# Will this change to a Trainium2 kernel pass its check?

The kernel runs 3 model parts in a row (ast, owsm, falcon3) on the 8 cores of one Trainium2 chip. It is written with Tile and Bass and kept as a source tree under src/, which a build step joins into one file. The check builds it, runs it in the instruction-level simulator with the race detector on, and compares the outputs with a reference. The source before the change passes.

## The change

~~~diff
--- a/src/ast/attend.py
+++ b/src/ast/attend.py
@@ -4,7 +4,7 @@
 from src.common.attention import Pipeline, Tile
 ALU = mybir.AluOpType
 def sent(a):
-    return a["send"][:, :, 0:80].rearrange("p s (b t) -> p s b t", b=2)
+    return a["send"][:, 0:640].rearrange("p (s b t) -> p s b t", s=8, b=2)
 def got(a):
     return a["recv"][:, 0:640].rearrange("p (b c) -> p b c", b=2)
 def run(s, l, ready, relayed):
@@ -22,7 +22,7 @@
         out = sent(a)[rows, :, h // 2, :]
         done.append(s.dve.step(nc.vector.tensor_scalar(out, mixed[rows, 0:Q].rearrange("p (c t) -> p c t", c=8), project.bias(s, project.VA + h // 2, rows), None, ALU.add)))
         return done[-1]
-    Pipeline(s, tiles, finish).run({1: lambda: s.pe.wait(*project.values(s, relayed))})
+    Pipeline(s, tiles, finish).run({1: lambda: s.pe.wait(*project.values(s, l, relayed))})
     arrived, free = s.exchange.scatter(f"scatter_a{l}", got(a), sent(a), "R p s b t -> s p b (R t)", [done[-1]])
     s.free.give("send", free)
     return arrived
--- a/src/ast/config.py
+++ b/src/ast/config.py
@@ -3,6 +3,6 @@
 Q_TILES = ((0, 107), (107, 107), (214, 106))
 EXCHANGES = ["gather_a0", "scatter_a0", "gather_a1", "scatter_a1", "y0"]
 TURN_BANKS, OUT_BANKS, UP_BANKS, BIAS_BANK, WARM_BANK = (4, 5), (0, 1), (2, 3, 6, 7), 7, 6
-WARM_NORM, WARM_GATHER, WARM_SCATTER, WARM_FEED = 14, 20, 12, 8
+WARM_NORM, WARM_GATHER, WARM_SCATTER, WARM_FEED = 14, 18, 8, 7
 HOLDS = [("load", "a0oA"), ("load", "a0down1"), ("used", "a0up5"), ("used", "a1up5")]
 
--- a/src/ast/feed.py
+++ b/src/ast/feed.py
@@ -8,7 +8,7 @@
 def run(s, l, after, meanwhile):
     nc, a = s.nc, s.a
     for i, b in enumerate(UP_BANKS):
-        hidden.open_bank(s, b, f"a{l}b_up", 128 * TILES * i, TILES, s.rows.pick(f"a{l}b_up", T))
+        hidden.open_bank(s, b, f"a{l}b_up", 128 * TILES * i, TILES, lambda lo: s.rows.pick(f"a{l}b_up", T, lo))
     warm.keep(s, TURN_BANKS[0], WARM_FEED)
     ready = norm.feed_forward(s, l, [after])
     meanwhile()
--- a/src/ast/norm.py
+++ b/src/ast/norm.py
@@ -17,7 +17,7 @@
         line.wait(mark)
         marks.append(line.step(copy(out, ps)))
         s.free.give(TURN_BANKS[i], marks[i])
-    got, sent = s.exchange.gather(f"gather_a{l}", a["hall"][:, :, 0:KT * T], a["xmine"][:, 0:KT * T], "R p f -> S p R f", marks)
+    got, sent = s.exchange.gather(f"gather_a{l}", a["hall"][:], a["xmine"][:, 0:KT * T], "R p f -> S p R f", marks)
     s.free.give("xmine", sent)
     return got
 def feed_forward(s, l, after):
--- a/src/ast/plan.py
+++ b/src/ast/plan.py
@@ -14,10 +14,14 @@
         down = ins["ast_w_down"][l].rearrange("(i k p) n -> p i k n", p=128, k=4)
         out += [Piece(f"a{l}down{i}", [128, 4, D], [(ALL, down[:, i])]) for i in range(6)]
     return out
-def rows(ins, r):
-    def both(n):
-        return [f"a{l}b_{n}" for l in range(LAYERS)], ins["ast_b_" + n][:, :]
-    return [(r, [(*both("up"), FF)]), (r + 2, [(*both(n), k) for n, k in (("q", 192), ("k", 192), ("v", 192), ("o", D), ("down", D))])]
+def names(n):
+    return [f"a{l}b_{n}" for l in range(LAYERS)]
+def rows(ins):
+    up = ins["ast_b_up"][:, :].rearrange("l (r f) -> (l r) f", f=1024)
+    return [(0, names("up"), FF // 1024, up, 0), (6, names("o"), 1, ins["ast_b_o"][:, :], 0), (8, names("down"), 1, ins["ast_b_down"][:, :], 0)]
+def projection_rows(ins):
+    return [(0, names(n), 1, ins["ast_b_" + n][:, :], 192 * i) for i, n in enumerate("qkv")]
 def columns(ins):
     return [([f"a{l}{n}" for l in range(LAYERS)], ins["ast_" + n][:, :].rearrange("l (k f) -> (l k) f", f=128)) for n in ("g_a", "b_a", "g_m", "b_m")]
+BIAS16 = ("a0b_a", LAYERS * KT)
 
--- a/src/ast/project.py
+++ b/src/ast/project.py
@@ -11,13 +11,13 @@
     w = s.stream.get(f"a{l}qkv", s.pe, s.dve)
     norm_bias = [s.cols[0].col16(f"a{l}b_a", k) for k in range(KT)]
     columns = [(f"a{l}b_{n}", lo, [w[:, k, PART[n] + lo:PART[n] + lo + 128] for k in range(KT)], norm_bias) for n, lo in COLUMNS.values()]
-    _, biases = fold.bias_columns(s, BIAS_BANK, 0, columns, [s.rows.ready(), s.cols[0].ready])
-    return fold.gains(s, s.a["wfold"], w, [s.cols[0].col(f"a{l}g_a", k) for k in range(KT)], [s.cols[0].ready]), biases
+    used, biases = fold.bias_columns(s, BIAS_BANK, 0, columns, [s.qrows.ready(), s.cols[0].ready])
+    return fold.gains(s, w, w, [s.cols[0].col(f"a{l}g_a", k) for k in range(KT)], [used]), biases
 def bias(s, c, rows=slice(0, 128)):
     return s.a["biases"][rows, c:c + 1]
 def keys_and_queries(s, l, got, folded, biases):
-    nc, a, pe, w = s.nc, s.a, s.pe, s.a["wfold"]
-    hall = a["hall"][:, :, 0:KT * T].rearrange("p c (k t) -> p c k t", k=KT)
+    nc, a, pe, w = s.nc, s.a, s.pe, s.stream.get(f"a{l}qkv")
+    hall = a["hall"][:].rearrange("p c (k t) -> p c k t", k=KT)
     warm.keep(s, WARM_BANK, WARM_GATHER)
     pe.wait(folded, got)
     half = bass.ds((s.core(pe) % 2) * HALF, HALF)
@@ -45,17 +45,16 @@
             done = s.dve.step(nc.vector.tensor_scalar(out, a.bank(qb, Q)[rows], bias(s, (QA, QB)[block], rows), 0.125, ALU.add, ALU.mult))
         marks.append((copied, done))
         s.free.give(qb, done)
-    s.stream.done(f"a{l}qkv", pe.last())
     return marks
 def relay(s, got):
     nc, a = s.nc, s.a
     s.pool.wait(got)
     for i in range(2):
-        src = a["hall"][:, 4 * i:4 * i + 4, 0:KT * T].rearrange("p c (k t) -> p k c t", k=KT)
+        src = a["hall"][:, 4 * i:4 * i + 4].rearrange("p c (k t) -> p k c t", k=KT)
         mark = s.pool.step(nc.gpsimd.tensor_copy(a["hallk"][:].rearrange("p k (c t) -> p k c t", c=C)[:, :, 4 * i:4 * i + 4], src))
     return mark
-def values(s, relayed):
-    nc, a, pe, w = s.nc, s.a, s.pe, s.a["wfold"]
+def values(s, l, relayed):
+    nc, a, pe, w = s.nc, s.a, s.pe, s.stream.get(f"a{l}qkv")
     pe.wait(relayed)
     marks = []
     for i, (b, n) in enumerate(((6, 2), (7, 2), (6, 1))):
@@ -68,5 +67,6 @@
         line.wait(pe.step(mm))
         marks.append(line.step(copy(a["v"][:, 2 * i:2 * i + n, :].rearrange("p j c -> p (j c)"), a.bank(b, 192 * n))))
         s.free.give(b, marks[-1])
+    s.stream.done(f"a{l}qkv", pe.last())
     return marks
 
--- a/src/common/arena.py
+++ b/src/common/arena.py
@@ -14,29 +14,31 @@
         at += size(shape, dtype)
     return out, at
 FIXED, AT = plan([
-    ("ident", [P, P], BF), ("flip", [P, P], BF), ("cols", [P, 384], F32), ("cols16", [P, 384], BF), ("stage", [P, 3, P], BF), ("zeros", [P, 512], BF), ("rows", [P, 3072], BF), ("stats", [P, 64], F32),
-    ("small", [P, 64], F32), ("biases", [P, 16], F32), ("x", [P, 1024], F32), ("y_bf", [P, 1024], BF), ("xhat", [P, 1024], BF),
-    ("xmine", [P, 8 * T], BF), ("hmine", [P, 8, T], BF), ("hall", [P, C, 8 * T], BF), ("send", [P, C, 84], BF), ("recv", [P, C * 84], BF),
-    ("hidt", [P, 24, T], BF),
+    ("ident", [P, P], BF), ("flip", [P, P], BF), ("cols", [P, 384], F32), ("cols16", [P, 32], BF), ("rows", [P, 1024], BF), ("qrows", [P, 640], BF),
+    ("stats", [P, 64], F32), ("small", [P, 64], F32), ("biases", [P, 16], F32), ("x", [P, 1024], F32), ("y_bf", [P, 1024], BF),
+    ("xhat", [P, 1024], BF), ("xmine", [P, 8 * T], BF), ("hmine", [P, 8, T], BF), ("hall", [P, C, 6 * T], BF), ("send", [P, 672], BF),
+    ("recv", [P, C * 84], BF), ("hidt", [P, 24, T], BF), ("spare", [P, 128], BF),
 ], BASE)
 ATTEND, ATTEND_END = plan([
-    ("hallk", [P, 6, C * T], BF), ("wfold", [P, 6, 576], BF), ("qt", [P, 2, 640], BF), ("kt", [P, 2, 640], BF),
-    ("v", [P, 5, 192], BF), ("prob", [P, 3, 640], BF), ("probt", [P, 3, 5, P], BF),
+    ("hallk", [P, 6, C * T], BF), ("qt", [P, 2, 640], BF), ("kt", [P, 2, 640], BF), ("v", [P, 5, 192], BF), ("prob", [P, 3, 640], BF), ("probt", [P, 2, 5, P], BF),
 ], AT)
 OWSM, OWSM_END = plan([
-    ("hloc", [P, 8, T], BF), ("aext", [P, 8, 82], BF), ("u32", [P, 1024], F32), ("uext", [P, 8, 86], BF),
-    ("edge", [P, 2, 40], BF), ("edges", [P, 10, 2, 40], BF), ("gated", [P, 8, 82], BF), ("pair", [P, 16, 82], BF),
-    ("merged", [P, 16, T], BF), ("hankel", [P, 2, 1152], BF), ("taps", [P, 40, P], BF), ("mtaps", [P, 48, P], BF),
-    ("valid", [P, 96], BF), ("pick", [P, 2, 96], BF), ("mixn", [P, 672], BF),
+    ("hloc", [P, 8, T], BF), ("aext", [P, 8, 82], BF), ("uext", [P, 8, 86], BF), ("edge", [P, 2, 40], BF), ("edges", [P, 10, 2, 40], BF),
+    ("valid", [P, 96], BF), ("pick", [P, 2, 96], BF), ("gated", [P, 8, 82], BF), ("pair", [P, 16, 82], BF), ("merged", [P, 16, T], BF),
+    ("taps", [P, 40, P], BF), ("mtaps", [P, 48, P], BF),
 ], ATTEND_END)
-SETUP, _ = plan([("raw", [P, 2, P], F32)], FIXED["hidt"][0])
-FALCON, FALCON_END = plan([
-    ("fh", [P, 16, 96], BF), ("fsilu", [P, 2, 384], F32), ("fhid", [P, 8, 96], BF), ("fpart", [P, 2048], BF),
-    ("fgot", [P, C, 256], BF), ("fres", [P, 256], BF), ("ffin", [P, 256], BF), ("fout", [P, C, 256], BF),
-], ATTEND["hallk"][0])
-assert FALCON_END <= ATTEND_END
+OVER = [
+    plan([("raw", [P, 2, P], F32)], FIXED["hidt"][0]), plan([("u32", [P, 1024], F32)], FIXED["hidt"][0]),
+    plan([("mixn", [P, 672], BF)], FIXED["send"][0]), plan([("hankel", [P, 2, 1152], BF)], OWSM["pair"][0]),
+    plan([("stage", [P, 3, P], BF)], OWSM["gated"][0]),
+    plan([("fall", [P, C, 8 * T], BF), ("fh", [P, 16, 96], BF), ("fsilu", [P, 2, 384], F32), ("fhid", [P, 8, 96], BF)], ATTEND["hallk"][0]),
+    plan([("fpart", [P, 2048], BF), ("fgot", [P, C, 256], BF), ("fres", [P, 256], BF), ("ffin", [P, 256], BF), ("fout", [P, C, 256], BF)], OWSM["taps"][0]),
+]
 RING = OWSM_END
-PLAN = FIXED | ATTEND | OWSM | SETUP | FALCON
+PLAN = FIXED | ATTEND | OWSM
+for over, _ in OVER:
+    PLAN = PLAN | over
+assert FIXED["hidt"][0] + size([P, 1024], F32) <= AT and OVER[5][1] <= ATTEND_END and OVER[6][1] <= OWSM_END
 class Arena:
     def __init__(self, tc):
         self.nc = tc.nc
--- a/src/common/attention.py
+++ b/src/common/attention.py
@@ -45,9 +45,9 @@
             mm = nc.tensor.transpose(out[:, j, :], self.prob(t)[:, 128 * j:128 * j + 128], s.a["ident"][0:n, 0:n])
         self.turned[t] = s.pe.step(mm)
         line = s.dve if t % 3 == 2 else s.act
-        line.wait(self.turned[t], *([self.mixed[t - 3]] if t >= 3 else []))
+        line.wait(self.turned[t], *([self.mixed[t - 2]] if t >= 2 else []))
         copy = nc.scalar.copy if line is s.act else nc.vector.tensor_copy
-        self.copied[t] = line.step(copy(s.a["probt"][:, t % 3, :, 0:n], out))
+        self.copied[t] = line.step(copy(s.a["probt"][:, t % 2, :, 0:n], out))
         s.free.give(b, self.copied[t])
     def mix(self, t):
         s, nc, x = self.s, self.nc, self.tiles[t]
@@ -56,7 +56,7 @@
             s.free.take(s.pe, of=[b])
         s.pe.wait(self.copied[t])
         for j in range(5):
-            mm = nc.tensor.matmul(s.a.bank(b, 512)[:, x.at:x.at + x.nq], x.v(j), s.a["probt"][:, t % 3, j, 0:x.nq], start=j == 0, stop=j == 4)
+            mm = nc.tensor.matmul(s.a.bank(b, 512)[:, x.at:x.at + x.nq], x.v(j), s.a["probt"][:, t % 2, j, 0:x.nq], start=j == 0, stop=j == 4)
         self.mixed[t] = s.pe.step(mm)
         if t + 1 == len(self.tiles) or self.tiles[t + 1].group != x.group:
             s.free.give(b, self.finish(x.group, s.a.bank(b, 512), self.mixed[t]))
--- a/src/common/fold.py
+++ b/src/common/fold.py
@@ -6,7 +6,7 @@
     s.free.take(pe, of=[bank])
     ps = s.a.bank(bank, n)
     for i, (name, lo, tiles, norm_bias) in enumerate(columns):
-        nc.tensor.matmul(ps[:, i:i + 1], s.rows.row(name, lo, 128), s.rows.pick(name, 1), start=True, stop=False)
+        nc.tensor.matmul(ps[:, i:i + 1], s.qrows.row(name, lo, 128), s.qrows.pick(name, 1), start=True, stop=False)
         for k, w in enumerate(tiles):
             mm = nc.tensor.matmul(ps[:, i:i + 1], w, norm_bias[k], start=False, stop=k == len(tiles) - 1)
     used = pe.step(mm)
--- a/src/common/hidden.py
+++ b/src/common/hidden.py
@@ -2,7 +2,7 @@
 def open_bank(s, bank, bias, lo, tiles, pick, n=T):
     s.free.take(s.pe, of=[bank])
     for j in range(tiles):
-        s.nc.tensor.matmul(s.a.bank(bank, tiles * n)[:, n * j:n * j + n], s.rows.row(bias, lo + 128 * j, 128), pick, start=j == 0, stop=False, skip_group_check=True)
+        s.nc.tensor.matmul(s.a.bank(bank, tiles * n)[:, n * j:n * j + n], s.rows.row(bias, lo + 128 * j, 128), pick(lo + 128 * j), start=j == 0, stop=False, skip_group_check=True)
 def add_tiles(s, bank, tiles, weights, rhs, ready=None, n=T):
     out = s.a.bank(bank, tiles * n)
     for k, r in enumerate(rhs):
--- a/src/common/setup.py
+++ b/src/common/setup.py
@@ -14,9 +14,11 @@
     for c, eps in ((norm.EPS, 1e-5), (norm.EPS6, 1e-6)):
         s.act.wait(s.dve.step(nc.vector.memset(a["stats"][:, c:c + 1], eps)))
     s.ident = consts.identity(s)
-    s.pe.wait(consts.fill(s, s.dve, "zeros"), s.ident)
-    s.cols = [Columns(s, s.act, 0, ast_plan.columns(ins))]
-    s.rows = Rows(s, ast_plan.rows(ins, 0) + owsm_plan.rows(ins, 4), consts.fill(s, s.pool, "rows"))
+    s.pe.wait(s.ident)
+    s.cols = [Columns(s, s.act, 0, ast_plan.columns(ins), ast_plan.BIAS16)]
+    s.qrows = Rows(s, "qrows", s.act, ast_plan.projection_rows(ins) + owsm_plan.projection_rows(ins), consts.fill(s, s.dve, "qrows"))
+    s.rows = Rows(s, "rows", s.sp, ast_plan.rows(ins) + owsm_plan.rows(ins), consts.fill(s, s.pool, "rows"))
+    s.core(s.pe), s.core(s.pool)
     return x.all()
 def rest(s):
     nc, a, ins = s.nc, s.a, s.ins
@@ -25,6 +27,7 @@
     s.dve.wait(*[consts.fill(s, s.pool, n) for n in ("qt", "kt", "send")][-1:])
     s.act.wait(s.pool.last())
     s.flip = consts.flip(s)
-    s.cols += [Columns(s, s.sp, 1, owsm_plan.columns(ins) + owsm_plan.taps(ins)), Columns(s, s.sp, 2, owsm_plan.merge_taps(ins) + falcon_plan.columns(ins))]
+    s.core(s.sp)
+    s.cols += [Columns(s, s.sp, 1, owsm_plan.columns(ins) + owsm_plan.taps(ins), owsm_plan.BIAS16, 16), Columns(s, s.sp, 2, owsm_plan.merge_taps(ins) + falcon_plan.columns(ins))]
     s.positions = owsm_plan.positions(s)
 
--- a/src/common/vectors.py
+++ b/src/common/vectors.py
@@ -1,28 +1,26 @@
 from src.common.arena import P
 from src.common.order import Loads
 class Rows:
-    def __init__(self, s, table, zeroed):
-        self.s, self.where, self.loads = s, {}, Loads(s.tc, "rows")
-        s.sp.wait(zeroed)
-        for r, vectors in table:
-            at = 0
-            for names, src, n in vectors:
-                for i, name in enumerate(names):
-                    self.where[name] = (r + i, at)
-                self.loads.start(s.nc.sync.dma_start(out=s.a["rows"][r:r + len(names), at:at + n], in_=src))
-                at += n
+    def __init__(self, s, tile, line, table, zeroed):
+        self.s, self.tile, self.where, self.loads = s, s.a[tile], {}, Loads(s.tc, tile)
+        line.wait(zeroed)
+        for r, names, n, src, at in table:
+            for i, name in enumerate(names):
+                self.where[name] = (r + i * n, at)
+            self.loads.start(line.eng.dma_start(out=self.tile[r:r + n * len(names), at:at + src.shape[-1]], in_=src))
     def ready(self):
         return self.loads.all()
     def row(self, name, lo, n):
-        r, at = self.where[name]
-        return self.s.a["rows"][:, at + lo:at + lo + n]
-    def pick(self, name, n):
-        r = self.where[name][0]
+        at = self.where[name][1] + lo % 1024
+        assert at + n <= self.tile.shape[-1]
+        return self.tile[:, at:at + n]
+    def pick(self, name, n, lo=0):
+        r = self.where[name][0] + lo // 1024
         one = self.s.a["ident"][:, r:r + 1]
         return one if n == 1 else one.broadcast_to([P, n])
 class Columns:
-    def __init__(self, s, line, block, table):
-        self.s, self.where, self.block, self.loads = s, {}, block, Loads(s.tc, f"cols{block}")
+    def __init__(self, s, line, block, table, also16=(), at16=0):
+        self.s, self.where, self.block, self.loads, self.at16 = s, {}, block, Loads(s.tc, f"cols{block}"), at16
         self.rows = 0
         for names, src in table:
             k = src.shape[0]
@@ -31,6 +29,7 @@
             self.loads.start(line.eng.dma_start(out=s.a["stage"][self.rows:self.rows + k, block, :], in_=src))
             self.rows += k
         assert self.rows <= P
+        self.first16, self.n16 = (self.where[also16[0]], also16[1]) if also16 else (0, 0)
     def turn(self, ident, bank):
         s, n = self.s, self.rows
         out = s.a.bank_bf(bank, P)[:, 0:n]
@@ -38,13 +37,15 @@
         s.free.take(s.pe, of=[bank])
         s.dve.wait(s.pe.step(s.nc.tensor.transpose(out, s.a["stage"][0:n, self.block, :], s.a["ident"][0:n, 0:n])))
         at = slice(128 * self.block, 128 * self.block + n)
-        s.dve.step(s.nc.vector.tensor_copy(s.a["cols"][:, at], out))
-        self.ready = s.dve.step(s.nc.vector.tensor_copy(s.a["cols16"][:, at], out))
+        self.ready = s.dve.step(s.nc.vector.tensor_copy(s.a["cols"][:, at], out))
+        if self.n16:
+            lo = self.first16 - 128 * self.block
+            self.ready = s.dve.step(s.nc.vector.tensor_copy(s.a["cols16"][:, self.at16:self.at16 + self.n16], out[:, lo:lo + self.n16]))
         s.free.give(bank, self.ready)
     def col(self, name, k):
         at = self.where[name] + k
         return self.s.a["cols"][:, at:at + 1]
     def col16(self, name, k):
-        at = self.where[name] + k
+        at = self.where[name] + k - self.first16 + self.at16
         return self.s.a["cols16"][:, at:at + 1]
 
--- a/src/common/warm.py
+++ b/src/common/warm.py
@@ -1,7 +1,8 @@
 def keep(s, bank, n):
     s.free.take(s.pe, of=[bank])
-    zeros = s.a["zeros"]
+    s.pe.wait(s.rows.ready())
+    rows = s.a["rows"]
     for _ in range(n):
-        mm = s.nc.tensor.matmul(s.a.bank(bank, 512), zeros[:, 0:128], zeros[:, 0:512], start=True, stop=True)
+        mm = s.nc.tensor.matmul(s.a.bank(bank, 512), rows[:, 0:128], rows[:, 512:1024], start=True, stop=True)
     s.pe.step(mm)
 
--- a/src/falcon3/norm.py
+++ b/src/falcon3/norm.py
@@ -19,12 +19,12 @@
     s.dve.wait(mark)
     copied = s.dve.step(nc.vector.tensor_copy(a["xmine"][:].rearrange("p (t k) -> p t k", k=XT), ps.rearrange("p k t -> p t k")))
     s.free.give(TURN_BANKS[0], copied)
-    got, sent = s.exchange.gather("gather_f", a["hall"][:], a["xmine"][:], "R p f -> S p R f", [copied])
+    got, sent = s.exchange.gather("gather_f", a["fall"][:], a["xmine"][:], "R p f -> S p R f", [copied])
     s.free.give("xmine", sent)
     return got
 def gain(s, got):
     nc, a = s.nc, s.a
-    tokens = a["hall"][:].rearrange("p c (t k) -> p (c t) k", k=XT)[:, FIRST:FIRST + N, :]
+    tokens = a["fall"][:].rearrange("p c (t k) -> p (c t) k", k=XT)[:, FIRST:FIRST + N, :]
     assert FIRST + N == C * T
     marks = []
     for k in range(KT):
--- a/src/owsm/edges.py
+++ b/src/owsm/edges.py
@@ -7,7 +7,6 @@
 def clear(s):
     nc, g = s.nc, s.pool
     g.step(nc.gpsimd.memset(s.a["edges"][:], 0.0))
-    g.step(nc.gpsimd.memset(s.a["mixn"][:], 0.0))
     g.step(nc.gpsimd.memset(s.a["valid"][:], 1.0))
     return g.step(nc.gpsimd.memset(s.a["edge"][:], 1.0))
 def gather(s, ready, cleared):
--- a/src/owsm/local.py
+++ b/src/owsm/local.py
@@ -19,7 +19,7 @@
     out = []
     for i, b in enumerate(LOC_BANKS):
         w = s.stream.get(f"out{i}")
-        hidden.open_bank(s, b, "b_out", 512 * i, 4, a["pick"][:, 0, 0:WIN], WIN)
+        hidden.open_bank(s, b, "b_out", 512 * i, 4, lambda lo: a["pick"][:, 0, 0:WIN], WIN)
         s.pe.wait(*gated)
         mark = s.pe.step(hidden.add_tiles(s, b, 4, lambda k, m: w[:, k, 128 * m:128 * m + 128], [a["gated"][:, k, :] for k in range(KT)], n=WIN))
         s.stream.done(f"out{i}", mark)
--- a/src/owsm/mlp.py
+++ b/src/owsm/mlp.py
@@ -26,7 +26,7 @@
 def run(s, after):
     nc, a = s.nc, s.a
     for i, b in enumerate(UP_BANKS):
-        hidden.open_bank(s, b, "b_mup", 512 * i, 4, s.rows.pick("b_mup", T))
+        hidden.open_bank(s, b, "b_mup", 512 * i, 4, lambda lo: s.rows.pick("b_mup", T, lo))
     warm.keep(s, WARM_BANK, WARM_MLP)
     ready = normed(s, after)
     s.free.take(s.act, of=["hidt"])
--- a/src/owsm/norm.py
+++ b/src/owsm/norm.py
@@ -16,7 +16,7 @@
         line, copy = ((s.dve, nc.vector.tensor_copy), (s.act, nc.scalar.copy))[i]
         line.wait(mark)
         copied.append(line.step(copy(out, ps)))
-    got, sent = s.exchange.gather("gather_o", a["hall"][:, :, 0:XT * T], a["xmine"][:, 0:XT * T], "R p f -> S p R f", copied)
+    got, sent = s.exchange.gather("gather_o", a["hall"][:], a["xmine"][:, 0:XT * T], "R p f -> S p R f", copied)
     s.free.give("xmine", sent)
     marks = [None, None]
     for half, line in ((0, s.dve), (1, s.act)):
--- a/src/owsm/output.py
+++ b/src/owsm/output.py
@@ -5,7 +5,7 @@
     recv = a["recv"][:].rearrange("p (r t) -> p r t", r=8)[:, :, 0:WIN]
     out = []
     for i, b in enumerate(ATT_BANKS):
-        hidden.open_bank(s, b, "b_o", 512 * i, 4, a["pick"][:, 1, 0:WIN], WIN)
+        hidden.open_bank(s, b, "b_o", 512 * i, 4, lambda lo: a["pick"][:, 1, 0:WIN], WIN)
     s.pe.wait(arrived)
     for i, b in enumerate(ATT_BANKS):
         w = s.stream.get(f"oo{i}")
--- a/src/owsm/plan.py
+++ b/src/owsm/plan.py
@@ -15,11 +15,18 @@
     return (by_columns(ins, "in", "in", (2, 3, 0, 1)) + [Piece("oqkv", [128, 3, 8, 128], qkv)] + by_columns(ins, "out", "out", range(2))
             + by_columns(ins, "oo", "o", range(2)) + by_rows(ins, "merge", "merge", (2, 3, 0, 1)) + by_columns(ins, "mup", "mup", range(4))
             + by_rows(ins, "mdown", "mdown", range(4)))
-def rows(ins, r):
-    groups = ((("b_in", 2048), ("b_o", 1024)), (("b_mup", 2048), ("b_out", 1024)), (("b_merge", 1024), ("b_mdown", 1024), ("b_q", 128), ("b_k", 128), ("b_v", 128)))
-    return [(r + i, [([n], ins["owsm_" + n][:].rearrange("(o n) -> o n", o=1), k) for n, k in g]) for i, g in enumerate(groups)]
+def rows(ins):
+    out, r = [], 10
+    for n in ("in", "mup", "o", "out", "merge", "mdown"):
+        src = ins["owsm_b_" + n][:].rearrange("(r f) -> r f", f=1024)
+        out.append((r, ["b_" + n], src.shape[0], src, 0))
+        r += src.shape[0]
+    return out
+def projection_rows(ins):
+    return [(2, ["b_" + n], 1, ins["owsm_b_" + n][:].rearrange("(r f) -> r f", r=1), 128 * i) for i, n in enumerate("qkv")]
 def columns(ins):
     return [([n], ins["owsm_" + n][:].rearrange("(k f) -> k f", f=128)) for n in ("g_a", "b_a", "g_g", "b_g", "g_s", "b_s", "g_m", "b_m")]
+BIAS16 = ("b_a", 8)
 def taps(ins):
     return [([f"tap{j}" for j in range(TAPS)], ins["owsm_taps"][:, :].rearrange("j (k f) -> (j k) f", f=128))]
 def merge_taps(ins):
--- a/src/owsm/project.py
+++ b/src/owsm/project.py
@@ -5,36 +5,32 @@
 ALU, ACT = mybir.AluOpType, mybir.ActivationFunctionType
 Q, K, V = range(3)
 def prepare(s):
-    nc, v, w, out = s.nc, s.dve, s.stream.get("oqkv", s.pe, s.dve), s.a["wfold"]
+    nc, v, w = s.nc, s.dve, s.stream.get("oqkv", s.pe, s.dve)
     norm_bias = [s.cols[1].col16("b_a", k) for k in range(KT)]
-    _, biases = fold.bias_columns(s, BIAS_BANK, 0, [(f"b_{n}", 0, [w[:, i, k, :] for k in range(KT)], norm_bias) for i, n in enumerate("qkv")], [])
+    used, biases = fold.bias_columns(s, BIAS_BANK, 0, [(f"b_{n}", 0, [w[:, i, k, :] for k in range(KT)], norm_bias) for i, n in enumerate("qkv")], [])
     by_tile = w[:].rearrange("p n k f -> p k n f")
-    into = out[:, :, 0:384].rearrange("p k (n f) -> p k n f", n=3)
-    mark = fold.gains(s, into, by_tile, [s.cols[1].col("g_a", k) for k in range(XT)], [])
-    twins = s.a["hallk"][:, 0:KT - XT, 0:384].rearrange("p k (n f) -> p k n f", n=3)
-    v.wait(fold.gains(s, twins, by_tile[:, XT:KT], [s.cols[1].col("g_a", k) for k in range(XT, KT)], []))
-    mark = v.step(nc.vector.tensor_tensor(into[:, 0:KT - XT], into[:, 0:KT - XT], twins, ALU.add))
-    s.free.give("hallk", mark)
-    return mark, biases
+    v.wait(fold.gains(s, by_tile, by_tile, [s.cols[1].col("g_a", k) for k in range(KT)], [used]))
+    return v.step(nc.vector.tensor_tensor(by_tile[:, 0:KT - XT], by_tile[:, 0:KT - XT], by_tile[:, XT:KT], ALU.add)), biases
 def clear(s):
     g = s.pool
+    s.free.take(g, of=["send"])
+    g.step(s.nc.gpsimd.memset(s.a["mixn"][:], 0.0))
     for h in range(2):
         g.wait(g.last())
         g.step(s.nc.gpsimd.memset(s.a["qt"][64 - 64 * h:128 - 64 * h, h, :], 0.0))
     g.wait(g.last())
     return g.last()
 def keys_and_queries(s, got, folded, biases, cleared):
-    nc, a, pe, w = s.nc, s.a, s.pe, s.a["wfold"]
-    hall = a["hall"][:, :, 0:XT * T].rearrange("p c (k t) -> p c k t", k=XT)
+    nc, a, pe, w = s.nc, s.a, s.pe, s.stream.get("oqkv")
+    hall = a["hall"][:].rearrange("p c (k t) -> p c k t", k=XT)
     pe.wait(folded, got)
     done = {}
     for n, banks in ((K, (0, 1)), (Q, (2, 3))):
         for i, b in enumerate(banks):
             s.free.take(pe, of=[b])
             for k in range(XT):
-                mm = nc.tensor.matmul(a.bank(b, 320), w[:, k, 128 * n:128 * n + 128], hall[:, 4 * i:4 * i + 4, k, :], start=k == 0, stop=k == XT - 1)
+                mm = nc.tensor.matmul(a.bank(b, 320), w[:, n, k, :], hall[:, 4 * i:4 * i + 4, k, :], start=k == 0, stop=k == XT - 1)
         done[n] = pe.step(mm)
-    s.stream.done("oqkv", done[Q])
     s.act.wait(done[K], biases)
     out = a["kt"][:, 0, :].rearrange("p (i c) -> p i c", i=2)
     keys = s.act.step(nc.scalar.activation(out, a.bank(0, 320, 2), ACT.Identity, bias=a["biases"][:, K:K + 1]))
@@ -49,13 +45,12 @@
 def relay(s, got):
     nc, a = s.nc, s.a
     s.pool.wait(got)
-    s.free.take(s.pool, of=["hallk"])
     for i in range(2):
-        src = a["hall"][:, 4 * i:4 * i + 4, 0:XT * T].rearrange("p c (k t) -> p k c t", k=XT)
+        src = a["hall"][:, 4 * i:4 * i + 4].rearrange("p c (k t) -> p k c t", k=XT)
         mark = s.pool.step(nc.gpsimd.tensor_copy(a["hallk"][:].rearrange("p k (c t) -> p k c t", c=C)[:, :, 4 * i:4 * i + 4], src))
     return mark
 def values(s, relayed):
-    nc, a, pe, w = s.nc, s.a, s.pe, s.a["wfold"]
+    nc, a, pe, w = s.nc, s.a, s.pe, s.stream.get("oqkv")
     pe.wait(relayed)
     marks = []
     for b, j0, n in ((6, 0, 4), (7, 4, 1)):
@@ -63,9 +58,10 @@
         for j in range(n):
             t = 128 * (j0 + j)
             for k in range(XT):
-                mm = nc.tensor.matmul(a.bank(b, 512)[:, 128 * j:128 * j + 128], a["hallk"][:, k, t:t + 128], w[:, k, 256:384], start=k == 0, stop=k == XT - 1)
+                mm = nc.tensor.matmul(a.bank(b, 512)[:, 128 * j:128 * j + 128], a["hallk"][:, k, t:t + 128], w[:, V, k, :], start=k == 0, stop=k == XT - 1)
         s.act.wait(pe.step(mm))
         marks.append(s.act.step(nc.scalar.copy(a["v"][:, j0:j0 + n, 0:128], a.bank(b, 128 * n).rearrange("p (j f) -> p j f", j=n))))
         s.free.give(b, marks[-1])
+    s.stream.done("oqkv", pe.last())
     return marks
 
--- a/src/owsm/unit.py
+++ b/src/owsm/unit.py
@@ -10,7 +10,7 @@
     for i, b in enumerate(UNIT_BANKS):
         w = s.stream.get(f"in{2 + i}")
         s.free.take(s.pe, of=[b])
-        nc.tensor.matmul(a.bank(b, 512)[0:T], s.rows.pick("b_in", T), s.rows.row("b_in", 1024 + 512 * i, 512), start=True, stop=False)
+        nc.tensor.matmul(a.bank(b, 512)[0:T], s.rows.pick("b_in", T, 1024), s.rows.row("b_in", 1024 + 512 * i, 512), start=True, stop=False)
         for k in range(KT):
             mm = nc.tensor.matmul(a.bank(b, 512)[0:T], a["hloc"][:, k, :], w[:, k, :], start=False, stop=k == KT - 1)
         mark = s.pe.step(mm)
@@ -20,7 +20,7 @@
         s.free.give(b, unit[-1])
     for i, b in enumerate(GATE_BANKS):
         w = s.stream.get(f"in{i}")
-        hidden.open_bank(s, b, "b_in", 512 * i, 4, s.rows.pick("b_in", T))
+        hidden.open_bank(s, b, "b_in", 512 * i, 4, lambda lo: s.rows.pick("b_in", T, lo))
         mark = s.pe.step(hidden.add_tiles(s, b, 4, lambda k, m: w[:, k, 128 * m:128 * m + 128], [a["hloc"][:, k, :] for k in range(KT)]))
         s.stream.done(f"in{i}", mark)
         s.act.wait(mark)
--- a/src/schedule.py
+++ b/src/schedule.py
@@ -50,7 +50,7 @@
     nc, a = s.nc, s.a
     y0, y1 = Result(s, "y0", 768), Result(s, "y1", 1024)
     names = ast_config.EXCHANGES + owsm_config.EXCHANGES + falcon_config.EXCHANGES
-    shared = [a[n][:] for n in ("hall", "recv", "edges", "fgot", "fout")] + [y0.rows[:, :], y1.rows[:, :]]
+    shared = [a[n][:] for n in ("hall", "recv", "edges", "fall", "fgot", "fout")] + [y0.rows[:, :], y1.rows[:, :]]
     with nc.allow_low_precision("bf16 matmul operands"), tc.collective(replica_groups=CORES, shared_outs=shared, sems=2 * len(names)) as handle:
         s.exchange = Exchange(s, handle, names)
         pieces = ast_plan.pieces(ins) + owsm_plan.pieces(ins) + falcon_plan.pieces(ins)
~~~

## Review

Nothing has been printed yet beyond the diff, which moves many tiles of src/common/arena.py onto shared bytes, folds weights in place and splits the bias rows into two tiles. In which order do the sections and their parts run in src/schedule.py?

~~~text
$ cat -n src/schedule.py | sed -n '1,73p'
1	from src.ast import config as ast_config
2	from src.ast import layer as ast_layer
3	from src.ast import plan as ast_plan
4	from src.common import setup
5	from src.common.arena import BF, T
6	from src.common.exchange import CORES, Exchange
7	from src.common.section import section
8	from src.common.state import State
9	from src.common.stream import Stream
10	from src.falcon3 import config as falcon_config
11	from src.falcon3 import down, hidden
12	from src.falcon3 import norm as falcon_norm
13	from src.falcon3 import plan as falcon_plan
14	from src.owsm import config as owsm_config
15	from src.owsm import edges
16	from src.owsm import layer as owsm_layer
17	from src.owsm import plan as owsm_plan
18	from src.owsm import taps
19	class Result:
20	    def __init__(self, s, name, width):
21	        self.s, self.name, self.width = s, name, width
22	        self.rows, self.home = s.nc.dram_tensor(name, [640, width], BF), s.tc.alloc_semaphore(name + "_home")
23	    def send(self, after):
24	        self.got, gone = self.s.exchange.gather(self.name, self.rows[:, :], self.s.a["y_bf"][0:T, 0:self.width], "R t d -> S (R t) d", [after])
25	        self.s.free.give("y_bf", gone)
26	    def arrive(self):
27	        self.s.pool.wait(self.got)
28	        self.s.nc.gpsimd.drain().then_inc(self.home, 1)
29	    def done(self):
30	        return self.home, 1, [self.rows[:, :]]
31	def layers(s, y0):
32	    mark, x = setup.begin(s), s.a["y_bf"][0:T, 0:768]
33	    clean, made = [], []
34	    def columns():
35	        for i, c in enumerate(s.cols[1:]):
36	            c.turn(s.ident, ast_config.TURN_BANKS[i])
37	        clean.append(edges.clear(s))
38	    def diagonals(l):
39	        made.append(taps.build(s, l, ast_config.LAYERS))
40	    def nothing():
41	        pass
42	    for l in range(ast_config.LAYERS):
43	        others = [nothing if l else lambda: setup.rest(s), nothing if l else columns, lambda: diagonals(l)]
44	        mark = ast_layer.run(s, l, x, [mark], others)
45	        x = s.a["x"][0:T, 0:768]
46	    last = mark
47	    return owsm_layer.run(s, mark, made[-1], clean[0], s.positions, lambda: y0.send(last), y0.arrive)
48	def run(tc, ins, outs):
49	    s = State(tc, ins, outs)
50	    nc, a = s.nc, s.a
51	    y0, y1 = Result(s, "y0", 768), Result(s, "y1", 1024)
52	    names = ast_config.EXCHANGES + owsm_config.EXCHANGES + falcon_config.EXCHANGES
53	    shared = [a[n][:] for n in ("hall", "recv", "edges", "fgot", "fout")] + [y0.rows[:, :], y1.rows[:, :]]
54	    with nc.allow_low_precision("bf16 matmul operands"), tc.collective(replica_groups=CORES, shared_outs=shared, sems=2 * len(names)) as handle:
55	        s.exchange = Exchange(s, handle, names)
56	        pieces = ast_plan.pieces(ins) + owsm_plan.pieces(ins) + falcon_plan.pieces(ins)
57	        s.stream = Stream(tc, s.sp, s.pe, a.touch, pieces, ast_config.HOLDS + owsm_config.HOLDS)
58	        with section(s, "layers", [y0.done()]):
59	            mark = layers(s, y0)
60	        nc.sync.dma_start(out=outs[0][:, :], in_=y0.rows[:, :])
61	        with section(s, "falcon", [y1.done()]):
62	            got = falcon_norm.send(s, mark)
63	            s.stream.release(got)
64	            y1.send(got)
65	            res = down.residual(s, y1.rows, y1.got)
66	            hid = hidden.run(s, falcon_norm.gain(s, got))
67	            y1.arrive()
68	            got = down.run(s, hid)
69	        nc.sync.dma_start(out=outs[1][:, :], in_=y1.rows[:, :])
70	        with section(s, "finish"):
71	            s.sp.wait(down.finish(s, got, res))
72	            s.exchange.settle()
73	        nc.sync.dma_start(out=outs[2][:, :], in_=a["fout"][0:96].rearrange("t r c -> t (r c)"))
~~~

The sections run as layers, falcon and finish; the ast layers come first, columns and edges.clear run inside layer 0, taps.build in each layer, and the remote targets now include fall. How do the waits, the marks and the free list in src/common/order.py work?

~~~text
$ cat -n src/common/order.py | sed -n '1,38p'
1	class Line:
2	    def __init__(self, tc, eng, name):
3	        self.eng, self.sem, self.n, self.seen = eng, tc.alloc_semaphore(name), 0, {}
4	    def step(self, inst):
5	        inst.then_inc(self.sem, 1)
6	        self.n += 1
7	        return self, self.n
8	    def last(self):
9	        return self, self.n
10	    def wait(self, *marks):
11	        for by, n in marks:
12	            if n > self.seen.get(by, 0):
13	                self.eng.wait_ge(by.sem, n)
14	                self.seen[by] = n
15	class Loads:
16	    def __init__(self, tc, name):
17	        self.sem, self.n = tc.alloc_semaphore(name), 0
18	    def start(self, dma):
19	        dma.then_inc(self.sem, 16)
20	        self.n += 16
21	    def all(self):
22	        return self, self.n
23	class Arrival:
24	    def __init__(self, handle):
25	        self.handle, self.sem, self.n = handle, handle.sem, 0
26	    def add(self, n):
27	        self.n += n
28	        return self, self.n
29	class Credits:
30	    def __init__(self):
31	        self.users = {}
32	    def take(self, *lines, of):
33	        for name in of:
34	            marks = self.users.pop(name, ())
35	            for line in lines:
36	                line.wait(*marks)
37	    def give(self, name, *marks):
38	        self.users[name] = [*self.users.get(name, ()), *marks]
~~~

Credits answered: take pops the marks of a name and give appends them. The new plan lays stage on gated, hankel on pair and merged, mixn on send, fall on hallk and qt. How does src/common/stream.py place pieces in the ring and when does a piece's space come free?

~~~text
$ cat -n src/common/stream.py | sed -n '1,43p'
1	from src.common import arena
2	from src.common.order import Loads
3	LANES = 4
4	class Piece:
5	    def __init__(self, name, shape, parts):
6	        self.name, self.shape, self.parts = name, shape, parts
7	        self.bytes = arena.size(shape, arena.BF)
8	class Stream:
9	    def __init__(self, tc, sp, pe, touch, pieces, holds):
10	        self.nc, self.sp, self.pe, self.touch, self.pieces = tc.nc, sp, pe, touch, pieces
11	        self.lanes = [Loads(tc, f"lane{i}") for i in range(LANES)]
12	        self.index = {p.name: i for i, p in enumerate(pieces)}
13	        self.next, self.used, self.tile, self.landed, self.holds = 0, [], {}, {}, []
14	        at, live = arena.RING, []
15	        for i, p in enumerate(pieces):
16	            if at + p.bytes > arena.END:
17	                at = arena.RING
18	            p.at, at = at, at + p.bytes
19	            p.need = max((j + 1 for j, q in live if q.at < p.at + p.bytes and p.at < q.at + q.bytes), default=0)
20	            live = [(j, q) for j, q in live if j >= p.need] + [(i, p)]
21	        for kind, name in holds:
22	            i = self.index[name]
23	            self.holds.append(i if kind == "load" else next(j for j, p in enumerate(pieces) if p.need > i + 1))
24	    def run(self):
25	        while self.next < len(self.pieces) and self.pieces[self.next].need <= len(self.used) and self.next not in self.holds[:1]:
26	            p, lane = self.pieces[self.next], self.lanes[self.next % LANES]
27	            self.sp.wait(lane.all(), *self.used[p.need - 1:p.need] if p.need else ())
28	            t = self.tile[p.name] = self.touch(self.nc.alloc_sbuf_tensor_at("w_" + p.name, p.shape, arena.BF, offset=p.at))
29	            for where, src in p.parts:
30	                lane.start(self.nc.sync.dma_start(out=t[where], in_=src))
31	            self.landed[p.name] = lane.all()
32	            self.next += 1
33	    def release(self, mark):
34	        self.holds.pop(0)
35	        self.sp.wait(mark)
36	        self.run()
37	    def get(self, name, *lines):
38	        for line in lines or (self.pe,):
39	            line.wait(self.landed[name])
40	        return self.touch(self.tile[name])
41	    def done(self, name, mark):
42	        self.used += [mark] * (self.index[name] + 1 - len(self.used))
43	        self.run()
~~~

Stream places pieces from RING to END and computes need from overlap; done fills earlier indices with the same mark, so the moved done of a0qkv and oqkv depends on call order. In which order does src/owsm/layer.py call project, local, attend and the others?

~~~text
$ cat -n src/owsm/layer.py | sed -n '1,22p'
1	from src.owsm import attend, edges, local, merge, mlp, norm, output, project, unit
2	def run(s, after, taps, clean, positions, y0_send, y0_home):
3	    got, hloc = norm.run(s, after)
4	    s.stream.release(got)
5	    x_ready = norm.residual(s, after)
6	    folded, biases = project.prepare(s)
7	    cleared = project.clear(s)
8	    unit_marks, gate = unit.project(s, hloc)
9	    centred = unit.centre(s, unit_marks)
10	    ready = project.keys_and_queries(s, got, folded, biases, cleared)
11	    relayed = project.relay(s, got)
12	    own = unit.turn(s, centred)
13	    edges_got = edges.gather(s, [*own, gate], clean)
14	    y0_send()
15	    s.dve.wait(clean)
16	    extended = []
17	    arrived = attend.run(s, [*ready, positions.all()], relayed, {6: lambda: extended.append(edges.extend(s, edges_got))})
18	    s.stream.release(arrived)
19	    y0_home()
20	    loc = local.run(s, extended[0], taps)
21	    att = output.run(s, arrived)
22	    return mlp.run(s, merge.run(s, att, loc, x_ready))
~~~

layer.py calls local.run after attend.run, so if values is called inside attend, oqkv's done, taken out of keys_and_queries, moves past relay, unit.turn, edges.gather and y0_send and into attend, still before local.run. What does the old src/owsm/project.py do with qt, kt, hallk, wfold and the done of oqkv, and where does clear stand?

~~~text
$ cat -n src/owsm/project.py | sed -n '1,70p'
1	from concourse import mybir
2	from src.common import fold
3	from src.common.arena import C, T
4	from src.owsm.config import BIAS_BANK, KT, XT
5	ALU, ACT = mybir.AluOpType, mybir.ActivationFunctionType
6	Q, K, V = range(3)
7	def prepare(s):
8	    nc, v, w, out = s.nc, s.dve, s.stream.get("oqkv", s.pe, s.dve), s.a["wfold"]
9	    norm_bias = [s.cols[1].col16("b_a", k) for k in range(KT)]
10	    _, biases = fold.bias_columns(s, BIAS_BANK, 0, [(f"b_{n}", 0, [w[:, i, k, :] for k in range(KT)], norm_bias) for i, n in enumerate("qkv")], [])
11	    by_tile = w[:].rearrange("p n k f -> p k n f")
12	    into = out[:, :, 0:384].rearrange("p k (n f) -> p k n f", n=3)
13	    mark = fold.gains(s, into, by_tile, [s.cols[1].col("g_a", k) for k in range(XT)], [])
14	    twins = s.a["hallk"][:, 0:KT - XT, 0:384].rearrange("p k (n f) -> p k n f", n=3)
15	    v.wait(fold.gains(s, twins, by_tile[:, XT:KT], [s.cols[1].col("g_a", k) for k in range(XT, KT)], []))
16	    mark = v.step(nc.vector.tensor_tensor(into[:, 0:KT - XT], into[:, 0:KT - XT], twins, ALU.add))
17	    s.free.give("hallk", mark)
18	    return mark, biases
19	def clear(s):
20	    g = s.pool
21	    for h in range(2):
22	        g.wait(g.last())
23	        g.step(s.nc.gpsimd.memset(s.a["qt"][64 - 64 * h:128 - 64 * h, h, :], 0.0))
24	    g.wait(g.last())
25	    return g.last()
26	def keys_and_queries(s, got, folded, biases, cleared):
27	    nc, a, pe, w = s.nc, s.a, s.pe, s.a["wfold"]
28	    hall = a["hall"][:, :, 0:XT * T].rearrange("p c (k t) -> p c k t", k=XT)
29	    pe.wait(folded, got)
30	    done = {}
31	    for n, banks in ((K, (0, 1)), (Q, (2, 3))):
32	        for i, b in enumerate(banks):
33	            s.free.take(pe, of=[b])
34	            for k in range(XT):
35	                mm = nc.tensor.matmul(a.bank(b, 320), w[:, k, 128 * n:128 * n + 128], hall[:, 4 * i:4 * i + 4, k, :], start=k == 0, stop=k == XT - 1)
36	        done[n] = pe.step(mm)
37	    s.stream.done("oqkv", done[Q])
38	    s.act.wait(done[K], biases)
39	    out = a["kt"][:, 0, :].rearrange("p (i c) -> p i c", i=2)
40	    keys = s.act.step(nc.scalar.activation(out, a.bank(0, 320, 2), ACT.Identity, bias=a["biases"][:, K:K + 1]))
41	    s.dve.wait(done[Q], biases, cleared)
42	    for h in range(2):
43	        r = slice(64 * h, 64 * h + 64)
44	        out = a["qt"][r, h, :].rearrange("p (i c) -> p i c", i=2)
45	        queries = s.dve.step(nc.vector.tensor_scalar(out, a.bank(2, 320, 2)[r], a["biases"][r, Q:Q + 1], 0.125, ALU.add, ALU.mult))
46	    for b in range(4):
47	        s.free.give(b, keys if b < 2 else queries)
48	    return keys, queries
49	def relay(s, got):
50	    nc, a = s.nc, s.a
51	    s.pool.wait(got)
52	    s.free.take(s.pool, of=["hallk"])
53	    for i in range(2):
54	        src = a["hall"][:, 4 * i:4 * i + 4, 0:XT * T].rearrange("p c (k t) -> p k c t", k=XT)
55	        mark = s.pool.step(nc.gpsimd.tensor_copy(a["hallk"][:].rearrange("p k (c t) -> p k c t", c=C)[:, :, 4 * i:4 * i + 4], src))
56	    return mark
57	def values(s, relayed):
58	    nc, a, pe, w = s.nc, s.a, s.pe, s.a["wfold"]
59	    pe.wait(relayed)
60	    marks = []
61	    for b, j0, n in ((6, 0, 4), (7, 4, 1)):
62	        s.free.take(pe, of=[b])
63	        for j in range(n):
64	            t = 128 * (j0 + j)
65	            for k in range(XT):
66	                mm = nc.tensor.matmul(a.bank(b, 512)[:, 128 * j:128 * j + 128], a["hallk"][:, k, t:t + 128], w[:, k, 256:384], start=k == 0, stop=k == XT - 1)
67	        s.act.wait(pe.step(mm))
68	        marks.append(s.act.step(nc.scalar.copy(a["v"][:, j0:j0 + n, 0:128], a.bank(b, 128 * n).rearrange("p (j f) -> p j f", j=n))))
69	        s.free.give(b, marks[-1])
70	    return marks
~~~

Open hazards: mixn on send, hankel on pair and merged, stage on gated, fall on hallk, qt. How does src/owsm/attend.py use mixn, send and hankel, and where is values called?

~~~text
$ cat -n src/owsm/attend.py | sed -n '1,23p'
1	import concourse.bass as bass
2	from concourse import mybir
3	from src.common.arena import T
4	from src.common.attention import Pipeline, Tile
5	from src.owsm import project
6	from src.owsm.config import WIN
7	ALU = mybir.AluOpType
8	def run(s, ready, relayed, hooks):
9	    nc, a = s.nc, s.a
10	    tiles = []
11	    for h in range(2):
12	        for i in range(5):
13	            window = a["hankel"][:, h, 512 - 128 * i:1152 - 128 * i]
14	            tiles.append(Tile(a["qt"][:, h, 128 * i:128 * i + 128], a["kt"][:, 0, :], lambda j: a["v"][:, j, 0:128], 128, 5 * h + i, 0, ready, (a["flip"][:], window)))
15	    def finish(g, mixed, mark):
16	        rows, t = slice(64 * (g // 5), 64 * (g // 5) + 64), 1 + 128 * (g % 5)
17	        s.dve.wait(mark)
18	        return s.dve.step(nc.vector.tensor_scalar(a["mixn"][rows, t:t + 128], mixed[rows, 0:128], a["biases"][rows, project.V:project.V + 1], None, ALU.add))
19	    Pipeline(s, tiles, finish).run({1: lambda: s.pe.wait(*project.values(s, relayed))} | hooks)
20	    m = a["mixn"][:]
21	    windows = bass.AP(tensor=m.tensor, offset=m.offset, ap=[list(m.ap[0]), [T, 8], [1, WIN]])
22	    recv = a["recv"][:].rearrange("p (r t) -> p r t", r=8)[:, :, 0:WIN]
23	    return s.exchange.scatter("scatter_o", recv, windows, "R p s t -> s p R t", [s.dve.last()])[0]
~~~

attend.py answers: values runs in hook 1 of the Pipeline, mixn itself is the scatter source, and hankel enters as the window of each Tile. How does src/common/attention.py order the probt slots, now two, against its readers, and which engine reads hankel?

~~~text
$ cat -n src/common/attention.py | sed -n '1,75p'
1	from concourse import mybir
2	ALU, ACT, AX = mybir.AluOpType, mybir.ActivationFunctionType, mybir.AxisListType
3	SCORES, TURN, MIX = ((0, 1), (2, 3)), (4, 5), (6, 7)
4	class Tile:
5	    def __init__(self, q, k, v, nq, group, at, ready, bias=None):
6	        self.q, self.k, self.v, self.nq, self.group, self.at, self.ready, self.bias = q, k, v, nq, group, at, ready, bias
7	class Pipeline:
8	    def __init__(self, s, tiles, finish):
9	        self.s, self.nc, self.tiles, self.finish = s, s.nc, tiles, finish
10	        self.seen, self.exp, self.scaled, self.turned, self.copied, self.mixed = ([None] * len(tiles) for _ in range(6))
11	        self.root = {}
12	    def small(self, t, kind):
13	        n = self.tiles[t].nq
14	        return self.s.a["small"][0:n, 3 * t + kind:3 * t + kind + 1]
15	    def prob(self, t):
16	        return self.s.a["prob"][0:self.tiles[t].nq, t % 3]
17	    def scores(self, t):
18	        s, nc, x = self.s, self.nc, self.tiles[t]
19	        s.pe.wait(*x.ready)
20	        s.free.take(s.pe, of=SCORES[t % 2])
21	        out = s.a.bank(SCORES[t % 2][0], 320, 2)[0:x.nq]
22	        for i in range(2):
23	            cols = slice(320 * i, 320 * i + 320)
24	            mm = nc.tensor.matmul(out[:, i, :], x.q, x.k[:, cols], start=True, stop=x.bias is None)
25	            if x.bias is not None:
26	                mm = nc.tensor.matmul(out[:, i, :], x.bias[0], x.bias[1][:, cols], start=False, stop=True)
27	        mark = s.pe.step(mm)
28	        s.dve.wait(mark)
29	        top = s.dve.step(nc.vector.tensor_reduce(self.small(t, 0), out, AX.XY, ALU.max, negate=True))
30	        s.act.wait(top, *([self.turned[t - 3]] if t >= 3 else []))
31	        self.exp[t] = s.act.step(nc.scalar.activation(self.prob(t).rearrange("q (i r) -> q i r", i=2), out, ACT.Exp, bias=self.small(t, 0), accum_out=self.small(t, 1)))
32	        for b in SCORES[t % 2]:
33	            s.free.give(b, self.exp[t])
34	    def scale(self, t):
35	        s, nc = self.s, self.nc
36	        s.dve.wait(self.exp[t])
37	        s.dve.wait(s.dve.step(nc.vector.reciprocal(self.small(t, 2), self.small(t, 1))))
38	        self.scaled[t] = s.dve.step(nc.vector.tensor_scalar(self.prob(t), self.prob(t), self.small(t, 2), None, ALU.mult))
39	    def turn(self, t):
40	        s, nc, n, b = self.s, self.nc, self.tiles[t].nq, TURN[t % 2]
41	        s.pe.wait(self.scaled[t])
42	        s.free.take(s.pe, of=[b])
43	        out = s.a.bank_bf(b, 640).rearrange("p (j q) -> p j q", j=5)[:, :, 0:n]
44	        for j in range(5):
45	            mm = nc.tensor.transpose(out[:, j, :], self.prob(t)[:, 128 * j:128 * j + 128], s.a["ident"][0:n, 0:n])
46	        self.turned[t] = s.pe.step(mm)
47	        line = s.dve if t % 3 == 2 else s.act
48	        line.wait(self.turned[t], *([self.mixed[t - 3]] if t >= 3 else []))
49	        copy = nc.scalar.copy if line is s.act else nc.vector.tensor_copy
50	        self.copied[t] = line.step(copy(s.a["probt"][:, t % 3, :, 0:n], out))
51	        s.free.give(b, self.copied[t])
52	    def mix(self, t):
53	        s, nc, x = self.s, self.nc, self.tiles[t]
54	        b = MIX[x.group % 2]
55	        if t == 0 or self.tiles[t - 1].group != x.group:
56	            s.free.take(s.pe, of=[b])
57	        s.pe.wait(self.copied[t])
58	        for j in range(5):
59	            mm = nc.tensor.matmul(s.a.bank(b, 512)[:, x.at:x.at + x.nq], x.v(j), s.a["probt"][:, t % 3, j, 0:x.nq], start=j == 0, stop=j == 4)
60	        self.mixed[t] = s.pe.step(mm)
61	        if t + 1 == len(self.tiles) or self.tiles[t + 1].group != x.group:
62	            s.free.give(b, self.finish(x.group, s.a.bank(b, 512), self.mixed[t]))
63	    def run(self, hooks):
64	        n = len(self.tiles)
65	        for t in range(n + 3):
66	            if t < n:
67	                self.scores(t)
68	            if t in hooks:
69	                hooks[t]()
70	            if 0 <= t - 1 < n:
71	                self.scale(t - 1)
72	            if 0 <= t - 2 < n:
73	                self.turn(t - 2)
74	            if 0 <= t - 3 < n:
75	                self.mix(t - 3)
~~~

attention.py answers: copied[t] at pass t+2 waits mixed[t-2] from pass t+1, by the loop in lines 65-75, so two probt slots are guarded; PE reads hankel in scores, lines 24-26. Which engine do src/common/fold.py's gains and bias_columns use, and what does each wait for?

~~~text
$ cat -n src/common/fold.py | sed -n '1,22p'
1	from concourse import mybir
2	ALU = mybir.AluOpType
3	def bias_columns(s, bank, at, columns, after):
4	    nc, pe, n = s.nc, s.pe, len(columns)
5	    pe.wait(*after)
6	    s.free.take(pe, of=[bank])
7	    ps = s.a.bank(bank, n)
8	    for i, (name, lo, tiles, norm_bias) in enumerate(columns):
9	        nc.tensor.matmul(ps[:, i:i + 1], s.rows.row(name, lo, 128), s.rows.pick(name, 1), start=True, stop=False)
10	        for k, w in enumerate(tiles):
11	            mm = nc.tensor.matmul(ps[:, i:i + 1], w, norm_bias[k], start=False, stop=k == len(tiles) - 1)
12	    used = pe.step(mm)
13	    s.dve.wait(used)
14	    done = s.dve.step(nc.vector.tensor_copy(s.a["biases"][:, at:at + n], ps))
15	    s.free.give(bank, done)
16	    return used, done
17	def gains(s, out, w, columns, after):
18	    v = s.dve
19	    v.wait(*after)
20	    for k, c in enumerate(columns):
21	        mark = v.step(s.nc.vector.tensor_scalar(out[:, k], w[:, k], c, None, ALU.mult))
22	    return mark
~~~

fold.py answers: gains runs on DVE alone and waits its after list, bias_columns returns the PE mark used and reads rows, now qrows, so in-place folding waits the raw reads. In src/common/exchange.py, which engine sends, and what mark does scatter return as free for send?

~~~text
$ cat -n src/common/exchange.py | sed -n '1,18p'
1	from src.common.order import Arrival
2	CORES = [list(range(8))]
3	class Exchange:
4	    def __init__(self, s, handle, names):
5	        self.s, self.cc = s, handle
6	        self.got = {n: Arrival(handle.sems[2 * i]) for i, n in enumerate(names)}
7	        self.sent = {n: Arrival(handle.sems[2 * i + 1]) for i, n in enumerate(names)}
8	    def _send(self, name, out, in_, after, how):
9	        nc, got, sent = self.s.nc, self.got[name], self.sent[name]
10	        self.s.pool.wait(*after)
11	        inc = self.cc.remote_dma_broadcast_einops(out, in_, remote_sem=got.handle, local_sem=sent.handle, **how)
12	        return got.add(inc), sent.add(nc.gpsimd.remote_dma_broadcast_local_sem_inc)
13	    def gather(self, name, out, in_, pattern, after):
14	        return self._send(name, out, in_, after, {"repeat": pattern})
15	    def scatter(self, name, out, in_, pattern, after):
16	        return self._send(name, out, in_, after, {"rearrange": pattern})
17	    def settle(self):
18	        self.s.pool.wait(*[(e, e.n) for e in (*self.sent.values(), *self.got.values()) if e.n])
~~~

exchange.py answers: Pool sends, and sent counts on a semaphore of its own for each exchange. Which lines write or read pair, merged, gated, stage, pick and row vectors?

~~~text
$ grep -rnE '"(pair|merged|gated|u32|hidt|stage|pick|valid|zeros|wfold|cols16|raw)"|rows\.(row|pick|where|ready)|col16' src
src/common/warm.py:3:    zeros = s.a["zeros"]
src/common/arena.py:17:    ("ident", [P, P], BF), ("flip", [P, P], BF), ("cols", [P, 384], F32), ("cols16", [P, 384], BF), ("stage", [P, 3, P], BF), ("zeros", [P, 512], BF), ("rows", [P, 3072], BF), ("stats", [P, 64], F32),
src/common/arena.py:20:    ("hidt", [P, 24, T], BF),
src/common/arena.py:23:    ("hallk", [P, 6, C * T], BF), ("wfold", [P, 6, 576], BF), ("qt", [P, 2, 640], BF), ("kt", [P, 2, 640], BF),
src/common/arena.py:27:    ("hloc", [P, 8, T], BF), ("aext", [P, 8, 82], BF), ("u32", [P, 1024], F32), ("uext", [P, 8, 86], BF),
src/common/arena.py:28:    ("edge", [P, 2, 40], BF), ("edges", [P, 10, 2, 40], BF), ("gated", [P, 8, 82], BF), ("pair", [P, 16, 82], BF),
src/common/arena.py:29:    ("merged", [P, 16, T], BF), ("hankel", [P, 2, 1152], BF), ("taps", [P, 40, P], BF), ("mtaps", [P, 48, P], BF),
src/common/arena.py:30:    ("valid", [P, 96], BF), ("pick", [P, 2, 96], BF), ("mixn", [P, 672], BF),
src/common/arena.py:32:SETUP, _ = plan([("raw", [P, 2, P], F32)], FIXED["hidt"][0])
src/common/setup.py:17:    s.pe.wait(consts.fill(s, s.dve, "zeros"), s.ident)
src/common/consts.py:7:    made = g.step(nc.gpsimd.affine_select(out=a["raw"][:, 1, :], in_=a["raw"][:, 0, :], pattern=pattern, compare_op=ALU.is_equal, fill=0.0, base=base, channel_multiplier=1))
src/common/consts.py:9:    return v.step(nc.vector.tensor_copy(a[out][:], a["raw"][:, 1, :]))
src/common/consts.py:11:    return _diagonal(s, "ident", [[-1, P]], 0, s.dve.step(s.nc.vector.memset(s.a["raw"][:, 0, :], 1.0)))
src/common/vectors.py:31:            self.loads.start(line.eng.dma_start(out=s.a["stage"][self.rows:self.rows + k, block, :], in_=src))
src/common/vectors.py:39:        s.dve.wait(s.pe.step(s.nc.tensor.transpose(out, s.a["stage"][0:n, self.block, :], s.a["ident"][0:n, 0:n])))
src/common/vectors.py:42:        self.ready = s.dve.step(s.nc.vector.tensor_copy(s.a["cols16"][:, at], out))
src/common/vectors.py:47:    def col16(self, name, k):
src/common/vectors.py:49:        return self.s.a["cols16"][:, at:at + 1]
src/common/fold.py:9:        nc.tensor.matmul(ps[:, i:i + 1], s.rows.row(name, lo, 128), s.rows.pick(name, 1), start=True, stop=False)
src/common/hidden.py:5:        s.nc.tensor.matmul(s.a.bank(bank, tiles * n)[:, n * j:n * j + n], s.rows.row(bias, lo + 128 * j, 128), pick, start=j == 0, stop=False, skip_group_check=True)
src/common/residual.py:19:        s.nc.tensor.matmul(s.a.bank(b, width)[0:T], s.rows.pick(bias, T), s.rows.row(bias, width * i, width), start=True, stop=False)
src/owsm/output.py:8:        hidden.open_bank(s, b, "b_o", 512 * i, 4, a["pick"][:, 1, 0:WIN], WIN)
src/owsm/output.py:16:        out.append(line.step(copy(a["pair"][:, 4 * i:4 * i + 4, :].rearrange("p k t -> p (k t)"), a.bank(b, 4 * WIN))))
src/owsm/edges.py:11:    g.step(nc.gpsimd.memset(s.a["valid"][:], 1.0))
src/owsm/edges.py:29:        mark = g.step(nc.gpsimd.tensor_copy(a["valid"][:, t:t + 1], slot[:, 0, FLAG:FLAG + 1]))
src/owsm/edges.py:32:        mark = g.step(nc.gpsimd.tensor_scalar(a["pick"][:, i, 0:WIN], a["valid"][:, 0:WIN], s.rows.pick(name, 1), None, ALU.mult))
src/owsm/mlp.py:29:        hidden.open_bank(s, b, "b_mup", 512 * i, 4, s.rows.pick("b_mup", T))
src/owsm/mlp.py:32:    s.free.take(s.act, of=["hidt"])
src/owsm/mlp.py:39:        done = s.act.step(nc.scalar.activation(a["hidt"][:, 4 * i:4 * i + 4, :].rearrange("p m t -> p (m t)"), a.bank(b, 320), ACT.Silu))
src/owsm/mlp.py:44:    return merge.tail(s, "mdown", a["hidt"], silu, range(16), last=True)
src/owsm/project.py:8:    nc, v, w, out = s.nc, s.dve, s.stream.get("oqkv", s.pe, s.dve), s.a["wfold"]
src/owsm/project.py:9:    norm_bias = [s.cols[1].col16("b_a", k) for k in range(KT)]
src/owsm/project.py:27:    nc, a, pe, w = s.nc, s.a, s.pe, s.a["wfold"]
src/owsm/project.py:58:    nc, a, pe, w = s.nc, s.a, s.pe, s.a["wfold"]
src/owsm/unit.py:13:        nc.tensor.matmul(a.bank(b, 512)[0:T], s.rows.pick("b_in", T), s.rows.row("b_in", 1024 + 512 * i, 512), start=True, stop=False)
src/owsm/unit.py:19:        unit.append(s.act.step(nc.scalar.activation(a["u32"][0:T, 512 * i:512 * i + 512], a.bank(b, 512)[0:T], ACT.Gelu_apprx_tanh)))
src/owsm/unit.py:23:        hidden.open_bank(s, b, "b_in", 512 * i, 4, s.rows.pick("b_in", T))
src/owsm/unit.py:32:    u = s.a["u32"][0:T]
src/owsm/merge.py:16:                nc.tensor.matmul(out, a["ident"][:], a["pair"][:, f, 1:T + 1], start=True, stop=False)
src/owsm/merge.py:18:                    mm = nc.tensor.matmul(out, a["mtaps"][:, MERGE_TAPS * f + j, :], a["pair"][:, f, j:j + T], start=False, stop=j == MERGE_TAPS - 1)
(69 lines in all)
~~~

The grep answers in part: residual.py line 19 picks single-row vectors, output.py line 16 copies into pair, and edges.py lines 11-32 build valid and pick; 29 lines were cut. In src/owsm/local.py, after what are pair and gated written?

~~~text
$ cat -n src/owsm/local.py | sed -n '1,29p'
1	from concourse import mybir
2	from src.common import hidden
3	from src.owsm.config import CONV_BANKS, KT, LOC_BANKS, TAPS, WIN
4	ALU = mybir.AluOpType
5	def run(s, extended, taps):
6	    nc, a = s.nc, s.a
7	    s.pe.wait(extended, taps)
8	    s.dve.wait(extended)
9	    gated = []
10	    for i, b in enumerate(CONV_BANKS):
11	        s.free.take(s.pe, of=[b])
12	        for k in range(4):
13	            for j in range(TAPS):
14	                mm = nc.tensor.matmul(a.bank(b, 4 * WIN)[:, WIN * k:WIN * k + WIN], a["taps"][:, TAPS * (4 * i + k) + j, :], a["uext"][:, 4 * i + k, j:j + WIN], start=j == 0, stop=j == TAPS - 1)
15	        s.dve.wait(s.pe.step(mm))
16	        src = a.bank(b, 4 * WIN).rearrange("p (k t) -> p k t", k=4)
17	        gated.append(s.dve.step(nc.vector.tensor_tensor(a["gated"][:, 4 * i:4 * i + 4, :], src, a["aext"][:, 4 * i:4 * i + 4, :], ALU.mult)))
18	        s.free.give(b, gated[-1])
19	    out = []
20	    for i, b in enumerate(LOC_BANKS):
21	        w = s.stream.get(f"out{i}")
22	        hidden.open_bank(s, b, "b_out", 512 * i, 4, a["pick"][:, 0, 0:WIN], WIN)
23	        s.pe.wait(*gated)
24	        mark = s.pe.step(hidden.add_tiles(s, b, 4, lambda k, m: w[:, k, 128 * m:128 * m + 128], [a["gated"][:, k, :] for k in range(KT)], n=WIN))
25	        s.stream.done(f"out{i}", mark)
26	        s.act.wait(mark)
27	        out.append(s.act.step(nc.scalar.copy(a["pair"][:, 8 + 4 * i:12 + 4 * i, :].rearrange("p k t -> p (k t)"), a.bank(b, 4 * WIN))))
28	        s.free.give(b, out[-1])
29	    return out
~~~

local.py line 27 answers: its half of pair (8 to 15) is written on ACT after PE work behind the hankel reads. Does the changed kernel pass the check, as the closed hazards suggest?

## Verdict

1. The change overlays tiles, folds weights in place, moves the qkv done into values, packs bias rows and cuts probt slots to two.
2. probt: copied[t] now waits mixed[t-2], issued one pass earlier (attention.py 63-75). Closed.
3. In-place folding: DVE waits the PE mark used (fold.py 12-21); PE waits folded. values runs in hook 1, before local.run's done (layer.py 17-20). Closed.
4. mixn on send: Pool takes send's sent mark before the memset; DVE waits cleared (project.py 41). Closed.
5. hankel: PE reads it in scores; pair is written after later PE marks (local.py 24-27, output.py 16). merged's writer was not opened, likely later. stage precedes gated.
6. fall on hallk and qt: a peer sends gather_f likely only after scatter_o, which follows this core's mixes (attend.py 18-23).
7. Rows: picks add lo // 1024, single-row users need none.
8. The heaviest risk, a remote write into fall, comes out ordered; the changed kernel likely passes the check.

Forecast: passes.

## The check

~~~text
tile_stack_ast_owsm_falcon3.py: 43 modules, 1353 lines
Relative error of output 0 in the simulator: 3.905e-03
Relative error of output 1 in the simulator: 4.941e-03
Relative error of output 2 in the simulator: 5.732e-03
1 passed
~~~

## What the pass rests on

The run passed with errors of 3.905e-03, 4.941e-03 and 5.732e-03, so the changed kernel passes. Its ring reuse rests on the qkv done of src/ast/project.py standing behind values. What exact lines do keys_and_queries and values of the changed src/ast/project.py end with?

~~~text
$ cat -n src/ast/project.py | sed -n '18,72p'
18	def keys_and_queries(s, l, got, folded, biases):
19	    nc, a, pe, w = s.nc, s.a, s.pe, s.stream.get(f"a{l}qkv")
20	    hall = a["hall"][:].rearrange("p c (k t) -> p c k t", k=KT)
21	    warm.keep(s, WARM_BANK, WARM_GATHER)
22	    pe.wait(folded, got)
23	    half = bass.ds((s.core(pe) % 2) * HALF, HALF)
24	    def chain(bank, lo, rhs):
25	        s.free.take(pe, of=[bank])
26	        for k in range(KT):
27	            mm = nc.tensor.matmul(a.bank(bank, Q), w[:, k, lo:lo + 128], rhs(k), start=k == 0, stop=k == KT - 1)
28	        return pe.step(mm)
29	    def keys(banks, lo):
30	        return [chain(b, lo, lambda k: hall[:, 4 * i:4 * i + 4, k, :]) for i, b in enumerate(banks)][-1]
31	    def queries(bank, lo):
32	        return chain(bank, lo, lambda k: hall[:, :, k, half])
33	    marks = []
34	    for block, c, lo, kb, qb in ((0, KA, 192, (0, 1), 2), (1, KB, 320, (4, 5), 3)):
35	        n = (128, 64)[block]
36	        s.act.wait(keys(kb, lo), biases)
37	        out = a["kt"][0:n, block, :].rearrange("p (i c) -> p i c", i=2)
38	        copied = s.act.step(nc.scalar.activation(out, a.bank(kb[0], Q, 2)[0:n], ACT.Identity, bias=bias(s, c, slice(0, n))))
39	        for b in kb:
40	            s.free.give(b, copied)
41	        s.dve.wait(queries(qb, 128 * block), biases)
42	        for h in range(2 - block):
43	            rows = slice(64 * h, 64 * h + 64)
44	            out = a["qt"][rows, block, Q * h:Q * h + Q]
45	            done = s.dve.step(nc.vector.tensor_scalar(out, a.bank(qb, Q)[rows], bias(s, (QA, QB)[block], rows), 0.125, ALU.add, ALU.mult))
46	        marks.append((copied, done))
47	        s.free.give(qb, done)
48	    return marks
49	def relay(s, got):
50	    nc, a = s.nc, s.a
51	    s.pool.wait(got)
52	    for i in range(2):
53	        src = a["hall"][:, 4 * i:4 * i + 4].rearrange("p c (k t) -> p k c t", k=KT)
54	        mark = s.pool.step(nc.gpsimd.tensor_copy(a["hallk"][:].rearrange("p k (c t) -> p k c t", c=C)[:, :, 4 * i:4 * i + 4], src))
55	    return mark
56	def values(s, l, relayed):
57	    nc, a, pe, w = s.nc, s.a, s.pe, s.stream.get(f"a{l}qkv")
58	    pe.wait(relayed)
59	    marks = []
60	    for i, (b, n) in enumerate(((6, 2), (7, 2), (6, 1))):
61	        s.free.take(pe, of=[b])
62	        for j in range(n):
63	            t = 128 * (2 * i + j)
64	            for k in range(KT):
65	                mm = nc.tensor.matmul(a.bank(b, 384)[:, 192 * j:192 * j + 192], a["hallk"][:, k, t:t + 128], w[:, k, 384:576], start=k == 0, stop=k == KT - 1)
66	        line, copy = ((s.act, nc.scalar.copy), (s.dve, nc.vector.tensor_copy), (s.act, nc.scalar.copy))[i]
67	        line.wait(pe.step(mm))
68	        marks.append(line.step(copy(a["v"][:, 2 * i:2 * i + n, :].rearrange("p j c -> p (j c)"), a.bank(b, 192 * n))))
69	        s.free.give(b, marks[-1])
70	    s.stream.done(f"a{l}qkv", pe.last())
71	    return marks
~~~

The lines answer: keys_and_queries ends at line 48 without a done, and values reports the qkv done at line 70, after its matmuls read columns 384 to 576. With the done reported at the end of keys_and_queries again, as before the change, does the run show an overwrite of a1qkv?

The done in values keeps the ring bytes of a qkv piece until the value matmuls have read them. In the new ring a1qkv lies at bytes 92928 to 99840 and in1 at 86016 to 94208, so in1 needs that done. When the done is reported after keys and queries, SP may load in1 once those matmuls finish, while values still reads columns 384 to 576 of k=0, bytes 93696 to 94080. No wait orders that load after the reads, so a data race should be reported.

~~~diff
--- a/src/ast/project.py
+++ b/src/ast/project.py
@@ -45,6 +45,7 @@
             done = s.dve.step(nc.vector.tensor_scalar(out, a.bank(qb, Q)[rows], bias(s, (QA, QB)[block], rows), 0.125, ALU.add, ALU.mult))
         marks.append((copied, done))
         s.free.give(qb, done)
+    s.stream.done(f"a{l}qkv", pe.last())
     return marks
 def relay(s, got):
     nc, a = s.nc, s.a
~~~

The build should pass and the run should stop with a RaceCondition between the load of w_in1 and a matmul read of w_a1qkv in values of layer 1; a conflicting-tensor message on the same bytes is the likely alternative.

~~~text
tile_stack_ast_owsm_falcon3.py: 43 modules, 1354 lines
E   concourse.bass_interp.WorkerRaceCondition: Worker process crashed during simulation: 1 (exit code 1), 2 (exit code 1), 3 (exit code 1), 4 (exit code 1), 5 (exit code 1), 6 (exit code 1), 7 (exit code 1), 8 (exit code 1)
E   Worker 1 raised bass_rust.RaceCondition: Single-core race (core 0)
E   WRITE(timed_kernel/w_in1_1295) without proper synchronization with prior op READ(timed_kernel/w_a1qkv_688) which is PE instruction #645, but this WRITE is only synchronized with PE instructions through #616. The current op is SDMA packets on HWDGE queue of SP (qSPDynamicHW) engines 0,1,2,3,4,5,6,7,8,9,10,11,12,13,14,15 (#60 on engine 0).
E   Prior Instruction I-1346 :  PE Matmult wait:S[act]>=37 out=[dt.float32@banks_set+3072:[[4096, 128], [1, 192]]] in=[dt.bfloat16@timed_kernel/w_a1qkv_688_set+384:[[3456, 128], [1, 192]], dt.bfloat16@timed_kernel/hallk_113_set+512:[[3840, 128], [1, 128]]] start_tensor_calc=True stop_tensor_calc=False tile_size=(128, 128) tile_position=(0, 0)  layer=timed_kernel
E   Current Instruction I-1296 :  SP DMACopy wait:S[pe]>=81 out=[dt.bfloat16@timed_kernel/w_in1_1295_set:[[4096, 128], [512, 8], [1, 512]]] in=[dt.bfloat16@owsm_w_in_set+512:[[2048, 128], [262144, 8], [1, 512]]] queue=qSPDynamicHW mode=Copy oob_is_err=True cce_op=AluOpType.bypass single_packet=False ant_dge_precooked=True  update:S[lane1]+=16 layer=timed_kernel
E   Prior READ AP: PhysicalAccessPattern(ap=[[3456, 128], [1, 192]], offset=384, dtype=dt.bfloat16, dynamic_ap_info=None, memref='timed_kernel/w_a1qkv_688', memsetref='timed_kernel/w_a1qkv_688_set', shape_register=None, bass_ap=None)
E   Current WRITE AP: PhysicalAccessPattern(ap=[[4096, 128], [512, 8], [1, 512]], offset=0, dtype=dt.bfloat16, dynamic_ap_info=None, memref='timed_kernel/w_in1_1295', memsetref='timed_kernel/w_in1_1295_set', shape_register=None, bass_ap=None)
E   Shadow view of prior READ:926
E   Shadow view of current WRITE:934
E   Prior Instruction Traceback:
E     File "test_sim_stack_ast_owsm_falcon3.py", line 1161, in test_tile_stack_ast_owsm_falcon3
E       _rtest()
E     File "test_sim_stack_ast_owsm_falcon3.py", line 867, in test_tile_stack_ast_owsm_falcon3
E       _ret = tile_stack_ast_owsm_falcon3_kernel(tc, ins, outs)
E     File "src/main.py:9, in tile_stack_ast_owsm_falcon3_kernel
E       schedule__run(tc, ins, outs)
E     File "src/schedule.py:59, in schedule__run
E       mark = schedule__layers(s, y0)
E     File "src/schedule.py:44, in schedule__layers
E       mark = ast_layer__run(s, l, x, [mark], others)
E     File "src/ast/layer.py:9, in ast_layer__run
E       arrived = ast_attend__run(s, l, ready, ast_project__relay(s, got))
E     File "src/ast/attend.py:25, in ast_attend__run
E       common_attention__Pipeline(s, tiles, finish).run({1: lambda: s.pe.wait(*ast_project__values(s, l, relayed))})
E     File "src/common/attention.py:69, in run
E       hooks[t]()
E     File "src/ast/attend.py:25, in <lambda>
E       common_attention__Pipeline(s, tiles, finish).run({1: lambda: s.pe.wait(*ast_project__values(s, l, relayed))})
E     File "src/ast/project.py:66, in ast_project__values
E       mm = nc.tensor.matmul(a.bank(b, 384)[:, 192 * j:192 * j + 192], a["hallk"][:, k, t:t + 128], w[:, k, 384:576], start=k == 0, stop=k == ast_config__KT - 1)
E   Current Instruction Traceback:
E     File "test_sim_stack_ast_owsm_falcon3.py", line 1161, in test_tile_stack_ast_owsm_falcon3
E       _rtest()
E     File "test_sim_stack_ast_owsm_falcon3.py", line 867, in test_tile_stack_ast_owsm_falcon3
E       _ret = tile_stack_ast_owsm_falcon3_kernel(tc, ins, outs)
E     File "src/main.py:9, in tile_stack_ast_owsm_falcon3_kernel
E       schedule__run(tc, ins, outs)
E     File "src/schedule.py:59, in schedule__run
E       mark = schedule__layers(s, y0)
E     File "src/schedule.py:44, in schedule__layers
...
E     File "src/common/stream.py:30, in run
E       lane.start(self.nc.sync.dma_start(out=t[where], in_=src))
E   caused by RuntimeError: in instruction I-1296: OpDebugInfo(OpDebugInfoData { op_name: None, tensorizer_id: None, filename: Some("tile_stack_ast_owsm_falcon3.py"), lineno: Some(179), bass_funcname: Some("common_stream__Stream.run"), kernel_name: Some("test_tile_stack_ast_owsm_falcon3:timed_kernel"), 
E   (The other workers' errors are in this exception's `raised`, and on stderr.)
1 failed
~~~

## Why

In src/ast/project.py, values now reads the folded weights from the ring piece a{l}qkv instead of wfold, and the change moves that piece's done behind those reads. Stream.run makes SP wait for the recorded PE mark before loading an overlapping piece. With done also reported at the end of keys_and_queries, the run stopped with a RaceCondition: the SP load of w_in1 waited for pe>=81 and was ordered only through PE instruction 616, while the read of w_a1qkv in values was instruction 645. The runs do not isolate the other choices, such as mixn on send, fall on hallk and qt, or two probt slots. In these runs, a qkv done placed after the last read of its ring piece held, and one placed before reads of that same piece in values raced.

Read before the verdict: src/schedule.py:1-73, src/common/order.py:1-38, src/common/stream.py:1-43, src/owsm/layer.py:1-22, src/owsm/project.py:1-70, src/owsm/attend.py:1-23, src/common/attention.py:1-75, src/common/fold.py:1-22, src/common/exchange.py:1-18, src/owsm/local.py:1-29.
